# Will this change to a Trainium2 kernel pass its check?

The kernel runs 3 model parts in a row (falcon3, mt5d, qwen306) on the 8 cores of one Trainium2 chip. It is written with Tile and Bass and kept as a source tree under src/, which a build step joins into one file. The check builds it, runs it in the instruction-level simulator with the race detector on, and compares the outputs with a reference. The source before the change passes.

## The change

~~~diff
--- a/src/common/exchange.py
+++ b/src/common/exchange.py
@@ -49,6 +49,8 @@
     env.exchanges.open(name, dst)
 def gather(env, name, src):
     env.exchanges.send(name, src, "repeat", "R p f -> S p R f")
+def stack(env, name, src):
+    env.exchanges.send(name, src, "repeat", "R p f -> S (R p) f")
 def collect(env, name, src):
     env.exchanges.collect(name, src)
 def spread(env, name, src):
--- a/src/common/norm.py
+++ b/src/common/norm.py
@@ -18,20 +18,4 @@
 def column_sums(env, out, parts):
     for i, part in enumerate(parts):
         env.nc.tensor.matmul(out, lhsT=env.sb["ones"][:], rhs=part, start=i == 0, stop=i == len(parts) - 1)
-def apply_norm(env, out, xg, r, K, T):
-    env.nc.vector.tensor_tensor(out, xg, r.unsqueeze(1).to_broadcast([128, K, T]), ALU.mult)
-def begin_norm(env, x, gain, K, T, tmp):
-    nc = env.nc
-    nc.scalar.activation(tmp["sq"], x, mybir.ActivationFunctionType.Square)
-    nc.vector.tensor_tensor(tmp["xg"], x, gain.unsqueeze(2).to_broadcast([128, K, T]), ALU.mult)
-def norm(env, out, K, T, width, tmp, bank):
-    ps = env.ps.tile([128, T], F32, bank, "norm")
-    column_sums(env, ps[:], [tmp["sq"][:, k, :] for k in range(K)])
-    inv_rms(env, tmp["r"], ps[:], width)
-    yield cost(K, T), 0.6 + T / 600
-    cut = K // 2 if T > 64 else K
-    for lo, hi in ((0, cut), (cut, K)):
-        if lo < hi:
-            apply_norm(env, out[:, lo:hi, :], tmp["xg"][:, lo:hi, :], tmp["r"], hi - lo, T)
-    yield 0, 0.25 + cut * T / 900
 
--- a/src/mt5d/ffn.py
+++ b/src/mt5d/ffn.py
@@ -54,9 +54,9 @@
     nc.scalar.copy(sb[f"m_y1n_{s}"][:, 0:384], nat[:, 0:3, :].rearrange("p k n -> p (k n)"))
     nc.vector.tensor_copy(sb[f"m_y1n_{s}"][:, 384:768], nat[:, 3:6, :].rearrange("p k n -> p (k n)"))
     exchange.gather(env, f"m3_{s}", sb[f"m_y1n_{s}"][:])
-    env.weaver.signal(f"m3_{s}", 6.0)
+    env.weaver.signal(f"m3_{s}", 3.5)
     yield cost(6, 128), 0
     yield f"m3_{s}"
     rows = env.outs[1].rearrange("(r p) n -> p r n", r=8)
-    nc.sync.dma_start(out=rows, in_=sb[f"m_y1all_{s}"][:])
+    nc.scalar.dma_start(out=rows, in_=sb[f"m_y1all_{s}"][:])
 
--- a/src/qwen306/attention.py
+++ b/src/qwen306/attention.py
@@ -1,33 +1,34 @@
 from concourse import mybir
 from src.common import gains
 from src.common.arena import BF16, F32
-from src.common.norm import begin_norm, inv_rms, norm
+from src.common.norm import inv_rms, inverse
 from src.common.pe import cost, mm_group, transpose
 from src.common.softmax import softmax
 from src.qwen306 import config as c
 ALU = mybir.AluOpType
 ACT = mybir.ActivationFunctionType
-def normed(env, x, gain, bank):
-    tmp = {name: env.sb["q_" + name][:] for name in ("sq", "xg", "r")}
-    begin_norm(env, x, gains.of(env, gain), c.K, c.B, tmp)
-    yield 0, 0.4
-    yield from norm(env, env.sb["q_h"][:], c.K, c.B, c.D, tmp, bank)
+def inverse_rms(env, sums):
+    inverse(env, env.sb["q_r"][:], sums, env.sb["q_sq"], c.K, c.D)
 def project(env, bank):
     nc, sb = env.nc, env.sb
-    yield "loaded:q_wv"
+    yield "folded:q_wv"
     ps = env.ps.tile([128, 512], F32, bank, "qkv")
     for i, (w, at) in enumerate((("q_wq", 0), ("q_wq", 128), ("q_wk", 0))):
-        mm_group(nc, ps[:, i * 16 : i * 16 + 16], [(sb[w][:, k, at : at + 128], sb["q_h"][:, k, :]) for k in range(c.K)])
-    mm_group(nc, ps[0:16, 128:256], [(sb["q_h"][:, k, :], sb["q_wv"][:, k, :]) for k in range(c.K)])
-    nc.scalar.activation(sb["q_sq3"][:], ps[:, 0:48], ACT.Square)
+        mm_group(nc, ps[:, i * 16 : i * 16 + 16], [(sb[w][:, k, at : at + 128], sb["q_x"][:, k, :]) for k in range(c.K)])
+        if i == 0:
+            inverse_rms(env, ps[:, 256:272])
+    mm_group(nc, ps[0:16, 128:256], [(sb["q_x"][:, k, :], sb["q_wv"][:, k, :]) for k in range(c.K)])
+    s, row = sb["q_s"], sb["q_r"][:].unsqueeze(1).to_broadcast([128, 3, c.B])
+    nc.vector.tensor_tensor(s[:].rearrange("p (i b) -> p i b", i=3), ps[:, 0:48].rearrange("p (i b) -> p i b", i=3), row, ALU.mult)
+    nc.scalar.activation(sb["q_sq3"][:], s[:], ACT.Square)
     nc.vector.tensor_copy(sb["q_vn"][:], ps[0:16, 128:256])
-    yield cost(24, 16) + cost(8, 128), 0.4
+    yield cost(32, 16) + cost(8, 128), 0.5
     sums = env.ps.tile([128, 48], F32, bank + 1, "sums")
     nc.tensor.matmul(sums[:], lhsT=sb["ones32"][:], rhs=sb["q_sq3"][:], start=True, stop=True)
     r = sb["q_r3"]
     inv_rms(env, r[:], sums[:], c.HEAD)
     for name, cols in (("qwen306_g_qn", slice(0, 32)), ("qwen306_g_kn", slice(32, 48))):
-        nc.vector.scalar_tensor_tensor(sb["q_qk"][:, cols], ps[:, cols], gains.of(env, name), r[:, cols], ALU.mult, ALU.mult)
+        nc.vector.scalar_tensor_tensor(sb["q_qk"][:, cols], s[:, cols], gains.of(env, name), r[:, cols], ALU.mult, ALU.mult)
     yield 0.3, 1.2
     turned = env.ps.tile([128, 48], F32, bank, "turned")
     nc.tensor.matmul(turned[:], lhsT=sb["q_rope"][:], rhs=sb["q_qk"][:], start=True, stop=True)
@@ -50,6 +51,8 @@
     nc.tensor.matmul(new, lhsT=sb["q_maskT"][:], rhs=sb["ident"][0 : c.B, 0 : c.B], start=False, stop=True)
     yield 2.4, 0.2
     yield from softmax(env, [(sb["q_p"][:], s[:, 0 : c.COLS], sb["q_stat"][:])], c.COLS)
+    own = sb["q_p"][:, c.PAST : c.COLS]
+    nc.vector.tensor_tensor(own, own, sb["q_r"][:], ALU.mult)
     yield "loaded:q_v3"
     pt = env.ps.tile([128, 5, 128], BF16, bank, "pt")
     for k in range(5):
--- a/src/qwen306/blocks.py
+++ b/src/qwen306/blocks.py
@@ -1,45 +1,63 @@
 from concourse import mybir
 from src.common import exchange
-from src.common.arena import BF16, F32
+from src.common.arena import F32
 from src.common.exchange import sum8
 from src.common.gate import silu_gate
-from src.common.pe import cost, mm_group, transpose
+from src.common.pe import cost, mm_group
 from src.qwen306 import config as c
-from src.qwen306.attention import normed
+from src.qwen306.attention import inverse_rms
 ALU = mybir.AluOpType
-def shared_sum(env, i, out, w, x, tiles, residual, bank):
+ACT = mybir.ActivationFunctionType
+def out_projection(env, bank):
     nc, sb = env.nc, env.sb
+    yield "loaded:q_wo"
     y = env.ps.tile([128, c.K, c.B], F32, bank, "y")
     for d in range(c.K):
-        mm_group(nc, y[:, d, :], [(w(k, d), x[:, k, :]) for k in range(tiles)])
-    nc.vector.tensor_copy(sb[f"q_send{i}"][:], y[:])
-    exchange.gather(env, f"q{i}", sb[f"q_send{i}"][:].rearrange("p k b -> p (k b)"))
-    env.weaver.signal(f"q{i}", 4.0)
-    yield cost(c.K * tiles, c.B), 0
-    yield f"q{i}"
-    total = sum8(env, sb[f"q_recv{i}"], 128, c.K * c.B, bank + 1, "qsum")
-    nc.vector.tensor_tensor(out, total[:].rearrange("p (k b) -> p k b", k=c.K), residual, ALU.add)
-    yield 0.6, 0.3
+        mm_group(nc, y[:, d, :], [(sb["q_wo"][:, k, d * 128 : d * 128 + 128], sb["q_mix"][:, k, :]) for k in range(c.G)])
+    nc.vector.tensor_copy(sb["q_send0"][:], y[:])
+    exchange.gather(env, "q0", sb["q_send0"][:].rearrange("p k b -> p (k b)"))
+    env.weaver.signal("q0", 4.0)
+    yield cost(c.K * c.G, c.B), 0
+    yield "q0"
+    total = sum8(env, sb["q_recv0"], 128, c.K * c.B, bank + 1, "qsum")
+    nc.vector.tensor_tensor(sb["q_x1"][:], total[:].rearrange("p (k b) -> p k b", k=c.K), sb["q_x"][:], ALU.add)
+    nc.scalar.activation(sb["q_sq"][:], sb["q_x1"][:], ACT.Square)
+    nc.vector.tensor_copy(sb["q_h"][:], sb["q_x1"][:])
+    yield 0.6, 0.5
 def ffn(env, bank):
     nc, sb = env.nc, env.sb
-    yield from normed(env, sb["q_x1"][:], "qwen306_g_m", bank)
-    yield "loaded:q_wu1"
-    gu = env.ps.tile([128, 6, c.B], F32, bank + 1, "gu")
+    yield "folded:q_wu1"
+    gu = env.ps.tile([128, 7, c.B], F32, bank, "gu")
     for m in range(6):
         w, cols = ("q_wg", "q_wu")[m // 3], slice((m % 3) * 128, (m % 3) * 128 + 128)
         mm_group(nc, gu[:, m, :], [(sb[f"{w}{k // 4}"][:, k % 4, cols], sb["q_h"][:, k, :]) for k in range(c.K)])
-    yield cost(48, c.B), 0.2
-    yield from silu_gate(env, sb["q_hid"][:], gu[:, 0:3, :], gu[:, 3:6, :], sb["q_th"][:], 48)
-    yield "loaded:q_wd1"
-    def down(k, d):
-        return sb[f"q_wd{d // 4}"][:, k, d % 4 * 128 : d % 4 * 128 + 128]
-    yield from shared_sum(env, 1, sb["q_y2"][:], down, sb["q_hid"], c.KH, sb["q_x1"][:], bank)
+        if m == 0:
+            inverse_rms(env, gu[:, 6, :])
+    scaled = sb["q_gu"]
+    nc.vector.tensor_tensor(scaled[:], gu[:, 0:6, :], sb["q_r"][:].unsqueeze(1).to_broadcast([128, 6, c.B]), ALU.mult)
+    yield cost(56, c.B), 0.4
+    yield from silu_gate(env, sb["q_hid"][:], scaled[:, 0:3, :], scaled[:, 3:6, :], sb["q_th"][:], 48)
 def output(env, bank):
     nc, sb = env.nc, env.sb
-    ps = env.ps.tile([c.B, c.K, 128], BF16, bank, "out")
+    yield "loaded:q_wd1"
+    send = sb["q_send1"]
+    for i, copy in enumerate((nc.vector.tensor_copy, nc.scalar.copy)):
+        y = env.ps.tile([c.B, 512], F32, bank + i, "y")
+        mm_group(nc, y[:], [(sb["q_hid"][:, k, :], sb[f"q_wd{i}"][:, k, :]) for k in range(c.KH)])
+        copy(send[:, i * 512 : i * 512 + 512], y[:])
+    exchange.stack(env, "q1", send[:])
+    env.weaver.signal("q1", 4.0)
+    yield cost(6, 512), 0
+    totals = [env.ps.tile([c.B, 512], F32, bank + i, "total") for i in range(2)]
     for k in range(c.K):
-        transpose(env, ps[:, k, :], sb["q_y2"][:, k, :])
-    nc.vector.tensor_copy(sb["q_out"][:], ps[:].rearrange("p k n -> p (k n)"))
+        out = totals[k // 4][:, k % 4 * 128 : k % 4 * 128 + 128]
+        nc.tensor.matmul(out, lhsT=sb["q_h"][:, k, :], rhs=sb["ident"][:], start=True, stop=False, skip_group_check=True)
+    yield cost(8, 128), 0
+    yield "q1"
+    for i, copy in enumerate((nc.vector.tensor_copy, nc.scalar.copy)):
+        half = slice(i * 512, i * 512 + 512)
+        nc.tensor.matmul(totals[i][:], lhsT=sb["q_sum"][:], rhs=sb["q_recv1"][:, half], start=False, stop=True, skip_group_check=True)
+        copy(sb["q_out"][:, half], totals[i][:])
     nc.sync.dma_start(out=env.outs[2][:, :], in_=sb["q_out"][:])
     yield 0.6, 0
 
--- a/src/qwen306/cache.py
+++ b/src/qwen306/cache.py
@@ -14,6 +14,12 @@
         out=sb["q_maskT"][:], in_=sb["q_maskT"][:], pattern=[[-4, 4], [-1, 16], [0, 2]],
         compare_op=ALU.is_equal, fill=consts.OFF, base=0, channel_multiplier=1,
     )
+    nc.gpsimd.memset(sb["q_sum"][:], 0.0)
+    for r in range(8):
+        nc.gpsimd.affine_select(
+            out=sb["q_sum"][:], in_=sb["q_sum"][:], pattern=[[-1, c.B]], compare_op=ALU.not_equal, fill=1.0,
+            base=-c.B * r, channel_multiplier=1,
+        )
     nc.gpsimd.memset(sb["q_qb"][:], 0.0)
     nc.gpsimd.memset(sb["q_qf"][:], 0.0)
 def rope_matrix(env):
--- a/src/qwen306/plan.py
+++ b/src/qwen306/plan.py
@@ -21,9 +21,9 @@
         Buf("q_x", [128, c.K, c.B], BF16),
         Buf("q_h", [128, c.K, c.B], BF16),
         Buf("q_sq", [128, c.K, c.B], BF16),
-        Buf("q_xg", [128, c.K, c.B], F32),
         Buf("q_r", [128, c.B], F32),
         Buf("q_r3", [128, 48], F32),
+        Buf("q_s", [128, 48], F32),
         Buf("q_sq3", [128, 48], F32),
         Buf("q_qk", [128, 48], BF16),
         Buf("q_vn", [c.B, 128], BF16),
@@ -35,13 +35,16 @@
         Buf("q_pt", [128, 5, 128], BF16),
         Buf("q_mix", [128, c.G, c.B], BF16),
         Buf("q_x1", [128, c.K, c.B], F32),
+        Buf("q_gu", [128, 2 * c.KH, c.B], F32),
         Buf("q_th", [128, c.KH, c.B], F32),
         Buf("q_hid", [128, c.KH, c.B], BF16),
-        Buf("q_y2", [128, c.K, c.B], BF16),
+        Buf("q_send0", [128, c.K, c.B], BF16),
+        Buf("q_recv0", [128, 8, c.K * c.B], BF16),
+        Buf("q_sum", [128, c.B], BF16),
+        Buf("q_send1", [c.B, c.D], BF16),
+        Buf("q_recv1", [128, c.D], BF16),
         Buf("q_out", [c.B, c.D], BF16),
     ]
-    for i in range(2):
-        a += [Buf(f"q_send{i}", [128, c.K, c.B], BF16), Buf(f"q_recv{i}", [128, 8, c.K * c.B], BF16)]
     return w + a
 def loads(env):
     add, ins = env.stream.add, env.ins
--- a/src/qwen306/tasks.py
+++ b/src/qwen306/tasks.py
@@ -1,29 +1,33 @@
 from concourse import mybir
-from src.common import exchange
+from src.common import exchange, gains
 from src.common.exchange import sum8
+from src.common.norm import fold
 from src.qwen306 import attention, blocks
 from src.qwen306 import config as c
-ALU = mybir.AluOpType
+ACT = mybir.ActivationFunctionType
+def fold_gains(env):
+    for gain, k, weights in (("qwen306_g_a", 0, ("q_wq", "q_wk", "q_wv")), ("qwen306_g_m", 0, ("q_wg0", "q_wu0")), ("qwen306_g_m", 4, ("q_wg1", "q_wu1"))):
+        for w in weights:
+            yield f"loaded:{w}"
+            yield from fold(env, env.sb[w], gains.of(env, gain)[:, k:], c.K if w[-1] in "qkv" else 4)
+            env.weaver.signal(f"folded:{w}", 0.5)
 def take(env, bank):
     nc, sb = env.nc, env.sb
     total = sum8(env, sb["m_yall_s"], 128, 96, bank, "y1")[:].rearrange("p (k t) -> p k t", k=6)
     nc.vector.tensor_copy(sb["q_x"][:, 0:6, :], total)
-    nc.scalar.copy(sb["q_x"][:, 6:8, :], total[:, 0:2, :])
-    yield 0.5, 0.3
+    nc.vector.tensor_copy(sb["q_x"][:, 6:8, :], total[:, 0:2, :])
+    nc.scalar.activation(sb["q_sq"][:, 0:6, :], total, ACT.Square)
+    nc.scalar.activation(sb["q_sq"][:, 6:8, :], total[:, 0:2, :], ACT.Square)
+    yield 0.5, 0.4
 def chain(env, bank):
     yield "m2_s"
     yield from take(env, bank)
     exchange.open(env, "q0", "q_recv0")
-    yield from attention.normed(env, env.sb["q_x"][:], "qwen306_g_a", bank)
     yield from attention.project(env, bank)
     yield "keys"
     yield from attention.attend(env, bank)
     exchange.open(env, "q1", "q_recv1")
-    yield "loaded:q_wo"
-    sb = env.sb
-    def out_proj(k, d):
-        return sb["q_wo"][:, k, d * 128 : d * 128 + 128]
-    yield from blocks.shared_sum(env, 0, sb["q_x1"][:], out_proj, sb["q_mix"], c.G, sb["q_x"][:], bank)
+    yield from blocks.out_projection(env, bank)
     yield from blocks.ffn(env, bank)
     yield from blocks.output(env, bank)
 
--- a/src/schedule.py
+++ b/src/schedule.py
@@ -68,6 +68,7 @@
         ("down_a1", ffn.down_part(env, a, 1, lambda env: env.weaver.signal("shares_a"))),
         ("down_b1", ffn.down_part(env, b, 1, lambda env: env.weaver.signal("shares_b"))),
         ("loads", last_loads(env)),
+        ("fold2", q_tasks.fold_gains(env)),
         ("reduce_a", output.reduce(env, a, "m0_w", "m1_w")),
         ("qwen306", q_tasks.chain(env, 6)),
         ("memory", memory.task(env, 2)),
~~~

## Review

No result has been printed yet; the change rewrites the qwen306 chain around folded gains, a new stack exchange and a new task fold2. Which files make up src/, and how many of them might place memory, run exchanges or order tasks?

~~~text
$ wc -l src/*
    1 src/NAME
  206 src/build.py
   54 src/common/arena.py
   27 src/common/consts.py
   46 src/common/env.py
   60 src/common/exchange.py
   30 src/common/gains.py
   27 src/common/gate.py
   36 src/common/norm.py
   14 src/common/pe.py
   12 src/common/pipeline.py
   55 src/common/rehearsal.py
   30 src/common/shards.py
   27 src/common/softmax.py
   37 src/common/stream.py
   86 src/common/weave.py
   27 src/falcon3/attention.py
   13 src/falcon3/config.py
   85 src/falcon3/ffn.py
   27 src/falcon3/oproj.py
   41 src/falcon3/output.py
  100 src/falcon3/plan.py
   55 src/falcon3/prep.py
   36 src/falcon3/qkv.py
   68 src/falcon3/tasks.py
    6 src/main.py
  142 src/mt5d/attention.py
   25 src/mt5d/config.py
   61 src/mt5d/ffn.py
   38 src/mt5d/memory.py
   73 src/mt5d/plan.py
   15 src/mt5d/prepare.py
   69 src/mt5d/tasks.py
   70 src/qwen306/attention.py
   44 src/qwen306/blocks.py
   41 src/qwen306/cache.py
    8 src/qwen306/config.py
   63 src/qwen306/plan.py
   28 src/qwen306/tasks.py
   81 src/schedule.py
 1964 total
~~~

The listing shows 40 files, with src/common/exchange.py at 60 lines holding the send path that the new stack function calls. How does send address the destination, count increments, and use the arrangement string with S, R, p and f?

~~~text
$ cat -n src/common/exchange.py | sed -n '1,60p'
1	from concourse import mybir
2	from concourse.replica_groups import get_cc_xor_peer_info
3	from src.common.arena import F32
4	GROUPS = [list(range(8))]
5	ARMS = 128
6	class Exchanges:
7	    def __init__(self, env, cc, declared):
8	        self.env, self.cc, self.declared, self.taken, self.live = env, cc, declared, 0, {}
9	    def sem(self):
10	        self.taken += 1
11	        return self.cc.sems[self.taken - 1]
12	    def open(self, name, dst):
13	        out, word = self.env.sb[dst][:], None
14	        if dst not in self.declared:
15	            word = self.sem()
16	            self.cc.shared_outs = (*self.cc.shared_outs, out)
17	            signal = self.cc.remote_sem_update_broadcast(word, release=[out])
18	            word = (word, signal.ins.remote_sem_inc())
19	        self.live[name] = (dst, word, self.sem())
20	    def send(self, name, src, how, pattern):
21	        dst, word, data = self.live.pop(name)
22	        self.env.lend(src)
23	        cc, out = self.cc, self.env.sb[dst][:]
24	        if word is not None:
25	            cc.wait_inc(*word, block_collective=True)
26	        inc = cc.remote_dma_broadcast_einops(out, src, remote_sem=data, **{how: pattern})
27	        cc.wait_inc(data, inc, acquire=[out])
28	    def collect(self, name, src):
29	        dst, word, data = self.live.pop(name)
30	        self.env.lend(src)
31	        cc, out, arrivals = self.cc, self.env.sb[dst][:], 0
32	        cc.wait_inc(*word, block_collective=True)
33	        self.env.nc.gpsimd.tensor_copy(out[:, 0], src)
34	        for rank in range(1, 8):
35	            arrivals += get_cc_xor_peer_info(rank, rank).peer_dma_mask.bit_count()
36	        for arm in self.env.tc.SwitchCoreId([mybir.EngineType.Pool], n=ARMS):
37	            rank = arm.logical % 8
38	            if rank == 0:
39	                cc.wait_inc(data, arrivals, acquire=[out])
40	            else:
41	                to = get_cc_xor_peer_info(arm.logical, rank)
42	                cc.remote_dma(
43	                    out[:, rank], src, remote_sem=data, pid=to.peer_pid, routing_id=to.peer_routing_id,
44	                    dma_engine_mask=to.peer_dma_mask,
45	                )
46	def open(env, name, dst, only_first=False):
47	    if only_first:
48	        env.nc.gpsimd.memset(env.sb[dst][:], 0.0)
49	    env.exchanges.open(name, dst)
50	def gather(env, name, src):
51	    env.exchanges.send(name, src, "repeat", "R p f -> S p R f")
52	def collect(env, name, src):
53	    env.exchanges.collect(name, src)
54	def spread(env, name, src):
55	    env.exchanges.send(name, src, "rearrange", "R p (S f) -> S p R f")
56	def sum8(env, recv, rows, cols, bank, name="sum"):
57	    ps = env.ps.tile([rows, cols], F32, bank, name)
58	    for r in range(8):
59	        env.nc.tensor.matmul(ps[:], lhsT=env.sb["ident"][0:rows, 0:rows], rhs=recv[:, r, :], start=r == 0, stop=r == 7)
60	    return ps
~~~

The listing gives src/common/weave.py 86 lines, and the change signals new names beginning with folded. How does the weaver resolve a yielded name, pick the next task, and treat a name that is not signalled yet?

~~~text
$ cat -n src/common/weave.py | sed -n '1,80p'
1	from src.common.pe import warm
2	PATIENCE = 1.3
3	OP = 0.3
4	SMALL_OP = 0.22
5	SMALL = ("short", "qwen306")
6	class Weaver:
7	    def __init__(self, env, order=None):
8	        self.env, self.now, self.step, self.events, self.banks = env, 0.0, 0, {}, {}
9	        self.replay, self.order, self.log, self.born = order, [], [], 0
10	        self.free = {"vector": 0.0, "scalar": 0.0}
11	    def signal(self, name, delay=0.0):
12	        assert name not in self.events, name
13	        self.events[name] = None
14	        self._raised.append((name, delay))
15	    def spawn(self, generator):
16	        self._spawned.append(generator)
17	    def ready_at(self, task):
18	        at, need = task["at"], task["need"]
19	        if need is not None and need.startswith("bank:"):
20	            at = max(at, self.banks.get(need, 0.0))
21	        elif need is not None:
22	            when = self.events.get(need)
23	            at = float("inf") if when is None else max(at, when)
24	        return at
25	    def may_run(self, task, soon):
26	        return task["name"] in self.urgent or self.now + task["pe"] <= soon + PATIENCE
27	    def new(self, name, generator):
28	        self.born += 1
29	        return dict(id=self.born, name=name, gen=generator, at=self.now, need=None, pe=0.0)
30	    def choose(self, live):
31	        while True:
32	            soon = min((self.ready_at(t) for t in live if t["name"] in self.urgent), default=float("inf"))
33	            ready = [t for t in live if self.ready_at(t) <= self.now and self.may_run(t, soon)]
34	            if ready:
35	                return ready[0]
36	            at = min(self.ready_at(t) for t in live if self.ready_at(t) > self.now)
37	            assert at < float("inf"), f"tasks wait for ever: {[(t['name'], t['need']) for t in live]}"
38	            if self.warm[0] <= self.now <= min(at - 0.5, self.warm[1]) and self.banks.get("bank:2", 0.0) <= self.now:
39	                return None
40	            self.now = at
41	    def delay(self, task):
42	        if task["pe"] > 3.0:
43	            return 0.0
44	        late, op = 0.0, SMALL_OP if task["name"] in SMALL else OP
45	        for engine, count in self.env.counts(self.step).items():
46	            start = max(self.now, self.free[engine])
47	            self.free[engine] = start + count * op
48	            late = max(late, start - self.now)
49	        return late
50	    def run(self, tasks, urgent, warm_times):
51	        self.urgent, self.warm = urgent, warm_times
52	        live = [self.new(name, gen) for name, gen in tasks]
53	        while live:
54	            if self.replay:
55	                task = next((t for t in live if t["id"] == self.replay[len(self.order)]), None)
56	            else:
57	                task = self.choose(live)
58	            self.order.append(task and task["id"])
59	            if task is None:
60	                warm(self.env, 1, 2)
61	                self.now += 0.25
62	                continue
63	            self.advance(live, task)
64	    def advance(self, live, task):
65	        held, task["need"], self._raised, self._spawned = task["need"], None, [], []
66	        self.step += 1
67	        self.env.begin(self.step)
68	        begun = self.now
69	        said = next(task["gen"], None)
70	        done = said is None
71	        said = said or (0.0, 0.0)
72	        if isinstance(said, str):
73	            task["need"] = said
74	        else:
75	            self.now += said[0]
76	            task["pe"] = said[0]
77	            task["at"] = self.now + said[1] + self.delay(task)
78	            if held is not None and held.startswith("bank:"):
79	                self.banks[held] = task["at"]
80	        place = live.index(task)
~~~

The lines show send as an optional word wait, a broadcast and a wait on data; a yielded name that is no bank stands at inf until it is signalled, and the assertion at line 37 raises when no task is ready and all that are left stand at inf. The memory side is open. How does src/common/arena.py place the buffers listed in the plans, and may two of them share bytes?

~~~text
$ cat -n src/common/arena.py | sed -n '1,54p'
1	from concourse import mybir
2	SBUF_BYTES = 207 * 1024
3	BANK = 2048
4	F32, BF16 = mybir.dt.float32, mybir.dt.bfloat16
5	WIDTH = {F32: 4, BF16: 2}
6	class Buf:
7	    def __init__(self, name, shape, dtype):
8	        self.name, self.shape, self.dtype = name, list(shape), dtype
9	        size = WIDTH[dtype]
10	        for n in shape[1:]:
11	            size *= n
12	        self.bytes = -(-size // 32) * 32
13	        self.offset = self.first = self.last = self.since = self.until = self.margin = None
14	def solve(bufs, slack=0.0):
15	    placed = []
16	    def apart(a, b):
17	        first, then = (a, b) if a.last < b.first else (b, a)
18	        margin = first.margin if first.margin > 5 else first.margin * slack
19	        return first.last < then.first and first.until + margin <= then.since
20	    for b in sorted(bufs, key=lambda b: (-b.bytes, b.first)):
21	        at = 0
22	        for o in sorted((o for o in placed if not apart(o, b)), key=lambda o: o.offset):
23	            if at + b.bytes <= o.offset:
24	                break
25	            at = max(at, o.offset + o.bytes)
26	        b.offset = at
27	        placed.append(b)
28	    return max(b.offset + b.bytes for b in placed)
29	def place(bufs, spans, clock, lent, loaded):
30	    used = [b for b in bufs if b.name in spans]
31	    for b in used:
32	        b.first, b.last = spans[b.name]
33	        b.since, b.until = clock[b.first], clock[b.last]
34	        b.margin = 12.0 if b.name in lent else 3.0
35	        if b.name in loaded:
36	            b.margin = 0.0
37	    for slack in (1.5, 1.0, 0.6, 0.3, 0.0):
38	        if solve(used, slack) <= SBUF_BYTES:
39	            return {b.name: b for b in used}
40	    raise AssertionError(f"SBUF plan needs {solve(used)} of {SBUF_BYTES} bytes")
41	class Arena:
42	    def __init__(self, pool, plan):
43	        self.pool, self.plan, self.tiles = pool, plan, {}
44	    def __getitem__(self, name):
45	        if name not in self.tiles:
46	            b = self.plan[name]
47	            self.tiles[name] = self.pool.tile(b.shape, b.dtype, name=name, offset=b.offset)
48	        return self.tiles[name]
49	class Banks:
50	    def __init__(self, pool):
51	        self.pool, self.count = pool, 0
52	    def tile(self, shape, dtype, bank, name="ps"):
53	        self.count += 1
54	        return self.pool.tile(list(shape), dtype, name=f"{name}_{self.count}", offset=bank * BANK)
~~~

The change imports inverse and fold from src/common/norm.py and deletes norm, begin_norm and apply_norm there. What are the signatures and operations of inverse and fold, and which buffers do they touch?

~~~text
$ cat -n src/common/norm.py | sed -n '1,36p'
1	from concourse import mybir
2	from src.common.pe import cost
3	ALU = mybir.AluOpType
4	ACT = mybir.ActivationFunctionType
5	AX = mybir.AxisListType
6	F32 = mybir.dt.float32
7	def inv_rms(env, out, ssq, width):
8	    nc = env.nc
9	    nc.scalar.activation(out, ssq, ACT.Ln, bias=env.sb["eps"][:], scale=1.0 / width)
10	    nc.scalar.activation(out, out, ACT.Exp, scale=-0.5)
11	def fold(env, w, gain, K):
12	    for k in range(K):
13	        env.nc.gpsimd.tensor_scalar(w[:, k, :], w[:, k, :], gain[:, k : k + 1], None, ALU.mult)
14	        yield 0, 0.4
15	def inverse(env, r, sums, sq, K, width):
16	    column_sums(env, sums, [sq[:, k, :] for k in range(K)])
17	    inv_rms(env, r, sums, width)
18	def column_sums(env, out, parts):
19	    for i, part in enumerate(parts):
20	        env.nc.tensor.matmul(out, lhsT=env.sb["ones"][:], rhs=part, start=i == 0, stop=i == len(parts) - 1)
21	def apply_norm(env, out, xg, r, K, T):
22	    env.nc.vector.tensor_tensor(out, xg, r.unsqueeze(1).to_broadcast([128, K, T]), ALU.mult)
23	def begin_norm(env, x, gain, K, T, tmp):
24	    nc = env.nc
25	    nc.scalar.activation(tmp["sq"], x, mybir.ActivationFunctionType.Square)
26	    nc.vector.tensor_tensor(tmp["xg"], x, gain.unsqueeze(2).to_broadcast([128, K, T]), ALU.mult)
27	def norm(env, out, K, T, width, tmp, bank):
28	    ps = env.ps.tile([128, T], F32, bank, "norm")
29	    column_sums(env, ps[:], [tmp["sq"][:, k, :] for k in range(K)])
30	    inv_rms(env, tmp["r"], ps[:], width)
31	    yield cost(K, T), 0.6 + T / 600
32	    cut = K // 2 if T > 64 else K
33	    for lo, hi in ((0, cut), (cut, K)):
34	        if lo < hi:
35	            apply_norm(env, out[:, lo:hi, :], tmp["xg"][:, lo:hi, :], tmp["r"], hi - lo, T)
36	    yield 0, 0.25 + cut * T / 900
~~~

fold captures its weight and gain once and yields between steps; project captures q_s and ffn captures q_gu across yields; arena.py reuses bytes by recorded spans. Does Recorder in src/common/rehearsal.py extend a span at each operation, or only at a lookup by name?

~~~text
$ cat -n src/common/rehearsal.py | sed -n '1,55p'
1	class Blank:
2	    def __init__(self, recorder=None, name=None):
3	        self.__dict__.update(recorder=recorder, buffer=name)
4	    def touch(self):
5	        if self.recorder:
6	            self.recorder.note(self.buffer)
7	    def __getattr__(self, name):
8	        return self
9	    def __call__(self, *args, **kwargs):
10	        touch([*args, *kwargs.values()])
11	        return self
12	    def __getitem__(self, key):
13	        return self
14	    def __iter__(self):
15	        return iter(())
16	    def __enter__(self):
17	        return self
18	    def __exit__(self, *args):
19	        return False
20	    def __mul__(self, other):
21	        return self
22	    __rmul__ = __add__ = __radd__ = __sub__ = __rsub__ = __mod__ = __mul__
23	class Engine(Blank):
24	    def __getattr__(self, name):
25	        return self if name == "wait_ge" else Instruction(self.recorder, self.buffer)
26	class Instruction(Blank):
27	    def touch(self):
28	        pass
29	    def __call__(self, *args, **kwargs):
30	        touch([*args, *kwargs.values()])
31	        self.recorder.count(self.buffer)
32	        return Blank()
33	class Machine(Blank):
34	    def __getattr__(self, name):
35	        return Engine(self.recorder, name) if name in ("vector", "scalar") else Blank()
36	def touch(things):
37	    for thing in things:
38	        if isinstance(thing, Blank):
39	            thing.touch()
40	        elif isinstance(thing, (list, tuple)):
41	            touch(thing)
42	class Recorder:
43	    def __init__(self, bufs):
44	        self.sizes = {b.name: b.bytes for b in bufs}
45	        assert len(self.sizes) == len(bufs), "two buffers of one name"
46	        self.step, self.spans, self.lent, self.counts = 0, {}, set(), {}
47	    def note(self, name):
48	        self.spans.setdefault(name, [self.step, self.step])[1] = self.step
49	    def count(self, engine):
50	        counts = self.counts.setdefault(self.step, {})
51	        counts[engine] = counts.get(engine, 0) + 1
52	    def __getitem__(self, name):
53	        self.sizes[name]
54	        self.note(name)
55	        return Blank(self, name)
~~~

The Recorder extends spans at operations, so captured handles in fold, q_s and q_gu stay live. Totals now hold banks 6 and 7 across the q1 wait: which tiles take which banks in src/falcon3?

~~~text
$ grep -rnE 'ps\.tile\(|sum8\(|bank|skip_group_check' src/falcon3
src/falcon3/config.py:11:    def __init__(self, name, half, banks):
src/falcon3/config.py:12:        self.name, self.half, self.banks, self.t0, self.n = name, half, banks, half * H, H
src/falcon3/output.py:16:    yield "bank:2"
src/falcon3/output.py:18:    y = sum8(env, sb[f"f_yall_{b.name}"], 128, 2 * b.n, 2, "y0")
src/falcon3/output.py:29:        yield "bank:2"
src/falcon3/output.py:30:        ps = env.ps.tile([b.n, 8, 128], BF16, 2, "nat")
src/falcon3/attention.py:8:    s = env.ps.tile([128, keys], F32, 4 + h, "s")
src/falcon3/attention.py:14:    pt = env.ps.tile([128, h + 1, 128], BF16, 6, "pt")
src/falcon3/attention.py:20:    mix = env.ps.tile([128, 2, 128], F32, 7, "mix")
src/falcon3/ffn.py:16:    yield "bank:2"
src/falcon3/ffn.py:17:    ps = env.ps.tile([128, c.H], F32, 2, "r")
src/falcon3/ffn.py:26:    ps = env.ps.tile([128, 4, b.n], F32, b.banks[i % 2], "gu")
src/falcon3/ffn.py:41:def down(env, b, lo, n, bank):
src/falcon3/ffn.py:45:    ps = env.ps.tile([128, n, b.n], F32, bank, "down")
src/falcon3/ffn.py:82:        yield from down(env, b, 8 * part + 4 * i, 4, b.banks[i])
src/falcon3/qkv.py:7:    lo, hi = (env.ps.tile([128, 2, c.T], F32, b, "qk") for b in range(2))
src/falcon3/qkv.py:8:    return lo, hi, [env.ps.tile([128, c.T], F32, 2 + h, "v") for h in range(2)]
src/falcon3/qkv.py:15:                nc.tensor.matmul(out[:, i, :], lhsT=lhsT, rhs=sb["f_xg"][:, j, :], start=start, stop=j == c.KT - 1, skip_group_check=True)
src/falcon3/prep.py:20:    cs = env.ps.tile([128, 2, c.T], BF16, 4, "cs")
src/falcon3/prep.py:27:    rb = env.ps.tile([128, c.T], F32, 5, "rb")
src/falcon3/prep.py:36:    ps = env.ps.tile([128, 4, 2, 2, 64], BF16, 6 + g % 2, "xt")
src/falcon3/prep.py:51:    ps = env.ps.tile([128, 2, c.T], BF16, 6, "xown")
src/falcon3/oproj.py:10:    y = [env.ps.tile([128, c.H + m], F32, 2 * m + h, "o") for m in range(2)]
~~~

The totals tiles get four start=True products per bank and one start=False product over all 512 columns of the bank, which none of the printed lines explains. What do the docs say of start, stop, the zeroing and the accumulate flags of a PSUM bank?

~~~text
$ grep -rnE 'start ?= ?(True|False)|skip_group_check|zero region|accumulat' docs
(library or docs, not printed)
~~~

docs/trainium-docs/memories/02-psum.md lines 13, 14, 105 and 111 say that a start clears status bits over the bank in the quadrants written, keeping the data. Does that page say what a later start=False product does to words whose bits a neighbour cleared?

~~~text
$ cat -n docs/trainium-docs/memories/02-psum.md | sed -n '103,135p'
(library or docs, not printed)
~~~

The grep over src/falcon3 showed that its attention and prep tiles also take banks 6 and 7, and qkv.py line 15 passes skip_group_check. What does the start argument there do, compared with the four start=True products of totals?

~~~text
$ cat -n src/falcon3/qkv.py | sed -n '1,36p'
1	from concourse import mybir
2	from src.common.arena import F32
3	from src.falcon3 import config as c
4	ALU = mybir.AluOpType
5	ACT = mybir.ActivationFunctionType
6	def accumulators(env):
7	    lo, hi = (env.ps.tile([128, 2, c.T], F32, b, "qk") for b in range(2))
8	    return lo, hi, [env.ps.tile([128, c.T], F32, 2 + h, "v") for h in range(2)]
9	def project(env, acc, g):
10	    nc, sb = env.nc, env.sb
11	    for j in range(g * 4, g * 4 + 4):
12	        for i, w in enumerate(("f_wq", "f_wk")):
13	            for out, e in ((acc[0], 0), (acc[1], 128)):
14	                lhsT, start = sb[f"{w}{g}"][:, j % 4, e : e + 128], j == 0 and i == 0
15	                nc.tensor.matmul(out[:, i, :], lhsT=lhsT, rhs=sb["f_xg"][:, j, :], start=start, stop=j == c.KT - 1, skip_group_check=True)
16	def values(env, acc, h):
17	    rows = slice(h * 128, (h + 1) * 128)
18	    for j in range(c.KT):
19	        lhsT, rhs = env.sb["f_xg"][:, j, rows], env.sb[f"f_wv{j // 8}"][:, j % 8, :]
20	        env.nc.tensor.matmul(acc[2][h][:], lhsT=lhsT, rhs=rhs, start=j == 0, stop=j == c.KT - 1)
21	        if j == c.KT - 1:
22	            env.nc.scalar.activation(env.sb["f_v"][:, h, :], acc[2][h][:], ACT.Copy, scale=env.sb["f_stat"][:, h : h + 1])
23	            env.weaver.signal(f"values{h}", 0.5)
24	        if j % 4 == 3:
25	            yield 0.53, 0
26	def rope(env, acc, h):
27	    nc, sb = env.nc, env.sb
28	    t, cols = sb[f"f_rt{h}"], slice(h * c.H, (h + 1) * c.H)
29	    cos, sin = (sb["f_rope"][:, i : i + 1, cols].to_broadcast([128, 2, c.H]) for i in range(2))
30	    lo, hi = acc[0][:, :, cols], acc[1][:, :, cols]
31	    nc.vector.tensor_tensor(t[:, 0], lo, cos, ALU.mult)
32	    nc.vector.tensor_tensor(t[:, 1], hi, sin, ALU.mult)
33	    nc.vector.tensor_tensor(t[:, 2], hi, cos, ALU.mult)
34	    nc.vector.tensor_tensor(t[:, 3], lo, sin, ALU.mult)
35	    (nc.gpsimd if h else nc.vector).tensor_tensor(sb["f_qk"][:, 0, :, cols], t[:, 0], t[:, 1], ALU.subtract)
36	    nc.vector.tensor_tensor(sb["f_qk"][:, 1, :, cols], t[:, 2], t[:, 3], ALU.add)
~~~

The page says a start=False product overwrites a word whose bit is clear; qkv.py line 14 starts its bank once. Which lines in lib/concourse hold these bits or the group check for the simulator?

~~~text
$ grep -rnE 'has_written|zero_region|first_mm|pending_zero|psum_accumulate' lib/concourse
(library or docs, not printed)
~~~

The grep over lib/concourse pointed to kernels/einsum.py line 600 alone, in Python and stubs; the Rust simulator is not open here. What does that kernel do about starts for several slices of one bank, given the overwrite rule on the PSUM page?

~~~text
$ cat -n lib/concourse/kernels/einsum.py | sed -n '590,630p'
(library or docs, not printed)
~~~

The comment at einsum.py lines 598 to 602 agrees that start=True resets the bits of the whole 2 KB bank its slice lands in; it names the case of a slice that straddles a bank, after which the slices packed beside it would overwrite where they next accumulate. SBUF size and the encoding of stack stay open. Does the check report wrong values in the third output?

## Verdict

1. The change folds gains on gpsimd, sends q1 as rows, and adds the residual of q1 on PE in output instead of in shared_sum.
2. Residual: shared_sum line 21 added it on vector after sum8, whose start is r == 0 alone. Now each totals bank gets four products of q_h with ident, each start=True, over 128 columns; then q_sum times q_recv1 covers all 512 columns with start=False.
3. 02-psum.md lines 111 to 129: each start=True clears the bits of the whole bank in the quadrant written, then sets its own columns. After four, the last 128 columns alone stay set. The final product adds there and overwrites the other 384. Three quarters of the output lose x1; skip_group_check likely hides it from the group check of the simulator. qkv.py line 14 starts each bank once. This weighs most and fires.
4. Captured handles: rehearsal.py lines 9 to 11 and 29 to 31 touch a buffer at each operation, so q_s, q_gu, weights and gains stay live.
5. Order: fold_gains waits for loaded names; project and ffn each wait for the last folded name among their own weights, so the folds precede the reads in the program.
6. Banks: y is copied before totals is taken.
7. Open: whether 16 rows stack into 128 partitions, the SBUF total, the 12.0 margin for lent sources, and the scalar queue blocking on m3. Each weighs less than step 3.

Forecast: wrong values.

## The check

~~~text
tile_stack_falcon3_mt5d_qwen306.py: 38 modules, 1818 lines
Relative error of output 0 in the simulator: 4.513e-03
Relative error of output 1 in the simulator: 7.306e-03
Relative error of output 2 in the simulator: 8.428e-01
E   AssertionError: relative error 8.427646e-01 > 2e-2 in output 2
E   assert 0.8427646489179325 < 0.02
1 failed
~~~

## Finding the cause

The check reports wrong values, a relative error of 0.8428 in output 2 and limits met in outputs 0 and 1, as step 3 of the trace held. The stack send and the SBUF plan also built and ran. Does one start per bank of totals bring output 2 under 2e-2?

The assertion names output 2, with error 0.8428 against 2e-2. In output of src/qwen306/blocks.py the loop over c.K puts four products of q_h with ident into each totals bank, each with start=True. Each start clears the has_written bits of the whole 2 KiB bank in the quadrant written, so after the fourth the last 128 columns alone have set bits. The product of q_sum and q_recv1 with start=False then adds in those 128 columns and overwrites the other 384, so x1 is lost in three of four column blocks. The line of the change that sets it off is the ident matmul with start=True. The first product of a bank has to start; the other three find clear bits and overwrite, which is the wanted store.

~~~diff
--- a/src/qwen306/blocks.py
+++ b/src/qwen306/blocks.py
@@ -51,7 +51,7 @@
     totals = [env.ps.tile([c.B, 512], F32, bank + i, "total") for i in range(2)]
     for k in range(c.K):
         out = totals[k // 4][:, k % 4 * 128 : k % 4 * 128 + 128]
-        nc.tensor.matmul(out, lhsT=sb["q_h"][:, k, :], rhs=sb["ident"][:], start=True, stop=False, skip_group_check=True)
+        nc.tensor.matmul(out, lhsT=sb["q_h"][:, k, :], rhs=sb["ident"][:], start=k % 4 == 0, stop=False, skip_group_check=True)
     yield cost(8, 128), 0
     yield "q1"
     for i, copy in enumerate((nc.vector.tensor_copy, nc.scalar.copy)):
~~~

The check likely passes: with one start per bank the three later residual products write fresh columns, the final product adds to all 512, and the error of output 2 likely falls to the order of 5e-3, with outputs 0 and 1 unchanged.

~~~text
tile_stack_falcon3_mt5d_qwen306.py: 38 modules, 1818 lines
Relative error of output 0 in the simulator: 4.513e-03
Relative error of output 1 in the simulator: 7.306e-03
Relative error of output 2 in the simulator: 7.388e-03
1 passed
~~~

## Why

In output of src/qwen306/blocks.py, four products of q_h with ident filled each totals tile, one bank of 512 columns, all with start=True. By docs/trainium-docs/memories/02-psum.md, on TRN2 a start=True matmul clears the has_written bits of the 2 KiB bank in the 32-partition quadrants it writes, writes its own columns and sets their bits, and leaves the other data; a start=False matmul adds where bits are set and overwrites elsewhere. So the q_sum product overwrote the residual in the first three column blocks of each bank. Output 2 stood at 8.428e-01; changing only that flag to k % 4 == 0 gave 7.388e-03 and a pass. What failed was restarting a bank between a block's product and its later accumulation; what held was one start for blocks still accumulating in one bank, as at src/falcon3/qkv.py line 14.

Read before the verdict: src/common/exchange.py:1-60, src/common/weave.py:1-80, src/common/arena.py:1-54, src/common/norm.py:1-36, src/common/rehearsal.py:1-55, docs/trainium-docs/memories/02-psum.md:103-135, src/falcon3/qkv.py:1-36, lib/concourse/kernels/einsum.py:590-630.
